# Will this change to a Trainium2 kernel pass its check?

The kernel runs 3 model parts in a row (ditl, santa, persimmon) on the 8 cores of one Trainium2 chip. It is written with Tile and Bass and kept as a source tree under src/, which a build step joins into one file. The check builds it, runs it in the instruction-level simulator with the race detector on, and compares the outputs with a reference. The source before the change passes.

## The change

~~~diff
--- a/src/persimmon/layer.py
+++ b/src/persimmon/layer.py
@@ -58,8 +58,15 @@
             values.sums(env, m, s, spread.pop())
     return step
 def collect(env):
-    m, steps = env.persimmon, (values.groups, values.mixes, lambda *args: None)
-    return lambda s, t: steps[t](env, m, s)
+    m = env.persimmon
+    def step(s, t):
+        if t in (0, 0.5, 1):
+            values.part(env, m, s, int(2 * t))
+        if t == 1:
+            values.weighted(env, m, s)
+        if t == 1.5:
+            values.mixes(env, m, s)
+    return step
 def mix(env, cc, slot):
     exchange.gather(cc, slot, env.persimmon.mixes[:], env.persimmon.mix[:], "R p k t -> S p R k t")
 def output(env, slot):
--- a/src/persimmon/values.py
+++ b/src/persimmon/values.py
@@ -2,7 +2,7 @@
 def sums(env, m, s, ready):
     nc, c, a = env.nc, env.consts, env.arena
     nc.tensor.wait_ge(s.dve.sem, ready)
-    ps, turned = a.bank(0), a.bank(2).bitcast(BF16)[0:64, 0:192]
+    ps, turned = a.bank(2), a.bank(3).bitcast(BF16)[0:64, 0:192]
     for h in range(4):
         nc.tensor.transpose(turned[:, 48 * h : 48 * h + 48], m.v[:, h, :], c.ident[0:48, 0:48])
     for i in range(9):
@@ -17,7 +17,7 @@
     by_pair = lambda ap: ap.rearrange("p (b h) -> p b h", h=4)
     s.dve.up(nc.vector.tensor_tensor(out=by_pair(m.vp[:]), in0=by_head(turned), in1=by_pair(m.vp[:]), op=MUL))
     s.free(s.pe, m.v, m.px, c.ident, c.ones)
-    s.free(s.dve, m.rec, m.vp, *a.banks(0, 2))
+    s.free(s.dve, m.rec, m.vp, *a.banks(2))
 def part(env, m, s, j):
     nc, o, v = env.nc, env.arena.bank(1), env.stream.get(f"c_v{j}")
     for g in range(8 * j, 8 * j + 8):
@@ -26,10 +26,8 @@
             last = nc.tensor.matmul(o[:, 16 * g : 16 * g + 16], v[:, g % 8, i * 128 : (i + 1) * 128], rhs, start=i == 0, stop=i == 3)
     s.pe.up(last)
     s.free(s.pe, v, m.px, env.arena.psum[1])
-def groups(env, m, s):
+def weighted(env, m, s):
     nc, o = env.nc, env.arena.bank(1)
-    for j in range(3):
-        part(env, m, s, j)
     nc.vector.wait_ge(s.pe.sem, s.pe.n)
     for rows in (slice(0, 64), slice(64, 128)):
         src = o[rows, 0:384].rearrange("p (g k n) -> p g k n", k=2, n=8)[:, :, rows.start // 64, :]
@@ -39,7 +37,7 @@
     s.free(s.dve, m.rec, m.vp, m.u, *env.arena.banks(0))
     m.mixed = s.dve.n
 def mixes(env, m, s):
-    nc, c, out = env.nc, env.consts, env.arena.bank(3)[:, 0:96]
+    nc, c, out = env.nc, env.consts, env.arena.bank(0)[:, 0:96]
     nc.tensor.wait_ge(s.dve.sem, m.mixed)
     for pair in range(2):
         for h in range(2):
@@ -48,5 +46,5 @@
     nc.scalar.wait_ge(s.pe.sem, s.pe.up(last))
     s.act.up(nc.scalar.copy(m.mix[:].rearrange("p r b -> p (r b)"), out))
     s.free(s.pe, m.u, c.stack)
-    s.free(s.act, m.mix, *env.arena.banks(2))
+    s.free(s.act, m.mix, *env.arena.banks(0))
 
--- a/src/santa/ffn.py
+++ b/src/santa/ffn.py
@@ -60,6 +60,8 @@
             def matmuls(bank):
                 for k in range(cfg.HID):
                     last = nc.tensor.matmul(bank, hids[k // 2][:, k % 2, t * 128 : (t + 1) * 128], ws[k // 2][:, k % 2, nb * 512 : (nb + 1) * 512], start=k == 0, stop=k == cfg.HID - 1)
+                    if between and k == 3:
+                        between(s, t - 0.5)
                 return last
             groups.run(matmuls, (nc.scalar, s.act, lambda bank: [nc.scalar.copy(part[:, t, :], bank)]))
             s.free(s.act, a.psum[groups.banks[t % 2]])
--- a/src/santa/layer.py
+++ b/src/santa/layer.py
@@ -31,6 +31,7 @@
         qkv.keys_values(env, m)
         exchange.settle(env, m.xt1)
         exchange.gather(cc, 1, m.kvs[:], m.kv[:], "R p k t -> S p R k t")
+        exchange.settle(env, m.kv)
         exchange.gather(cc, 2, m.xs0[:], m.xt0[:], "R p k i -> S p R k i")
         out.load(env, m)
         persimmon.load(env)
@@ -153,13 +154,16 @@
                     g(s, t) if callable(g) else g.get(t, lambda s: None)(s)
             return f
         down(env, cc, 0, 0, 2, 1, persimmon.score(env))
-        down(env, cc, 1, 0, 1, 2, steps({2: total((4,), 0, (0,), 4)}, persimmon.weigh(env)))
+        down(env, cc, 1, 0, 1, 2, steps({2: total((4, 5), 0, (0, 2), 4)}, persimmon.weigh(env)))
+        exchange.to_core_0(env, cc, *ready)
+        ready.clear()
+        for nb in (0, 2):
+            store(env, 0, nb)
         def go(env):
+            exchange.to_core_0(env, cc, *ready)
             persimmon.mix(env, cc, 3)
-            exchange.to_core_0(env, cc, *ready)
-            for nb in (0, 2, 1):
-                store(env, 0, nb)
-        down(env, cc, 2, 0, 3, 3, steps(persimmon.collect(env), {0: total((5,), 0, (2,), 5), 1: total((6,), 0, (1,), 4)}), go, last=True)
+            store(env, 0, 1)
+        down(env, cc, 2, 0, 3, 3, steps(persimmon.collect(env), {0: total((6,), 0, (1,), 5)}), go, last=True)
         late = [persimmon.output(env, 7)]
         warm.up(env, 4, 2, 0)
         late += add_up(env, (8,), 0, (3,), 1, 5, go=True)
~~~

## Review

The diff adds a new call between(s, t - 0.5) in ffn.py and, in src/santa/layer.py, adds a settle between two gathers and moves the sends to core 0 and the stores. This look starts from the ffn.py hunk: which banks does the down pass use, and when was between called before the change?

~~~text
$ cat -n src/santa/ffn.py | sed -n '30,100p'
30	        s.free(s.pe, m.h2s1a, m.h2s1b, *w_up(env))
31	        s.free(s.act, m.cols)
32	def gelu(env, m, s, g, n, bank, bias):
33	    out = getattr(m, f"hid{g}{n // 2}")[:, n % 2, :].rearrange("p (t s i) -> p s t i", t=3, s=8)
34	    return env.nc.scalar.activation(out, bank[:, 0:384].rearrange("p (s t i) -> p s t i", s=8, t=3), ACT.Gelu_apprx_tanh, bias=m.cols[:, bias + n : bias + n + 1])
35	def up(env, m, g, part, bias, steps={}):
36	    nc, a = env.nc, env.arena
37	    with section(env, f"b_up{g}{part}", part % 2) as s:
38	        groups = Groups(env, s, (4, 5))
39	        for n in (2 * part, 2 * part + 1):
40	            if n % 2 in steps:
41	                steps[n % 2](s)
42	            def matmuls(bank):
43	                for k in range(cfg.KT):
44	                    last = nc.tensor.matmul(bank[:, 0:384], weights(env, n, k), moving(m, g, k), start=k == 0, stop=k == cfg.KT - 1)
45	                return last
46	            groups.run(matmuls, (nc.scalar, s.act, lambda bank: [gelu(env, m, s, g, n, bank, bias)]))
47	            s.free(s.act, a.psum[4 + n % 2])
48	        if g == 0 and part == 3:
49	            nc.scalar.preload_act_table(ACT.Exp)
50	        env.stream.go(nc.tensor)
51	        s.free(s.pe, *tokens(m, g), *w_up(env))
52	        s.free(s.act, getattr(m, f"hid{g}{part}"), m.cols)
53	def down(env, m, g, nb, i, between=None):
54	    nc, a, hids = env.nc, env.arena, [getattr(m, f"hid{g}{i}") for i in range(4)]
55	    part = getattr(m, f"part{g}{nb % (4, 3)[g]}")
56	    ws = [env.stream.get(f"b_down{j}") for j in range(4)]
57	    with section(env, f"b_down{g}{nb}", i % 2) as s:
58	        groups = Groups(env, s, (6, 7) if i % 2 == 0 else (7, 6))
59	        for t in range(3):
60	            def matmuls(bank):
61	                for k in range(cfg.HID):
62	                    last = nc.tensor.matmul(bank, hids[k // 2][:, k % 2, t * 128 : (t + 1) * 128], ws[k // 2][:, k % 2, nb * 512 : (nb + 1) * 512], start=k == 0, stop=k == cfg.HID - 1)
63	                return last
64	            groups.run(matmuls, (nc.scalar, s.act, lambda bank: [nc.scalar.copy(part[:, t, :], bank)]))
65	            s.free(s.act, a.psum[groups.banks[t % 2]])
66	            out = s.act.n
67	            if between:
68	                between(s, t)
69	        env.stream.go(nc.tensor)
70	        s.free(s.pe, *hids, *ws)
71	        s.free(s.act, part, at=out)
72	    return part
73	def add_up(env, m, s, g, nbs, b, stats=None, go=False):
74	    nc, a, pair = env.nc, env.arena, nbs[0] % 2
75	    fold, ps, cols = env.consts.fold[:].rearrange("p t f -> p (t f)"), a.bank(b), slice(512 * pair, 512 * pair + 512)
76	    zs, y, x1 = [getattr(m, f"z{nb}") for nb in nbs], (m.ya, m.yb)[pair] if g else getattr(m, f"yo{nbs[0]}"), (m.x10, m.x11)[g]
77	    rows = slice(0, 128) if len(nbs) == 2 else slice(64 * (nbs[0] // 2), 64 * (nbs[0] // 2) + 64)
78	    if len(nbs) == 2:
79	        nc.tensor.matmul(ps, m.zeros[:], env.consts.blocks[0:1].rearrange("p b f -> p (b f)"), start=True, stop=False, skip_group_check=True)
80	    for t in range(3):
81	        f = fold[:, 48 * t : min(48 * t + 64, 144)]
82	        for nb, z in zip(nbs, zs):
83	            at = 64 * (nb // 2)
84	            last = nc.tensor.matmul(ps[at : at + f.shape[1]], f, z[:, t, :], start=t == 0 and len(nbs) == 1, stop=t == 2, skip_group_check=True)
85	    if go:
86	        env.stream.go(nc.tensor)
87	    nc.vector.wait_ge(s.pe.sem, s.pe.up(last))
88	    n = s.dve.up(nc.vector.tensor_tensor(out=y[rows], in0=ps[rows], in1=x1[rows, cols], op=ADD))
89	    s.free(s.dve, *a.banks(b))
90	    if stats is not None:
91	        nc.vector.wait_ge(s.dve.sem, n)
92	        s.dve.up(nc.vector.bn_stats(out=stats[rows, 6 * pair : 6 * pair + 6], in_=y[rows]))
93	        s.free(s.dve, stats)
94	    s.free(s.pe, *zs, env.consts.fold, *((m.zeros, env.consts.blocks) if len(nbs) == 2 else ()))
95	    s.free(s.dve, y, x1)
96	    return [y[64 * (nb // 2) : 64 * (nb // 2) + 48] for nb in nbs]
~~~

The down pass uses banks 6 and 7, and between ran after each group at t 0, 1 and 2; the change adds -0.5, 0.5 and 1.5 inside the matmuls. This look, from the layer.py hunk, asks: at which t do the persimmon steps of score, weigh and collect act?

~~~text
$ cat -n src/persimmon/layer.py | sed -n '1,80p'
1	from src.common import consts, exchange
2	from src.persimmon import keys, ln, out, plan, prepare, proj, scores, softmax, values, weights
3	from src.persimmon import rotate as turns
4	def load(env):
5	    m = env.persimmon = env.arena.table("c", plan.TABLE)
6	    prepare.load(env, m)
7	def coefficients(env):
8	    for t in (env.santa.ya, env.santa.yb, env.persimmon.work):
9	        env.nc.gpsimd.memset(t[:], 1.0)
10	    prepare.coefficients(env, env.persimmon)
11	    consts.ready_pool(env)
12	def turn_keys(env, ns, which, banks=(6, 7, 4, 5)):
13	    keys.turn(env, env.persimmon, ns, which, banks)
14	def load_projection(env, i):
15	    weights.projection(env, i)
16	def load_values(env, js):
17	    weights.values(env, js)
18	def load_output(env):
19	    weights.out(env)
20	def level(env):
21	    m = env.santa
22	    return lambda s: ln.level(env, env.persimmon, s, (m.ya, m.yb), m.pairs32)
23	def norm(env):
24	    return lambda s: ln.run(env, env.persimmon, s)
25	def share(env, cc, slot, slot2):
26	    m = env.persimmon
27	    exchange.scatter(cc, slot, m.hp[:], m.h[:].rearrange("p k t -> p (k t)"), "R (S i) f -> S (R i) f", i=16)
28	    exchange.gather(cc, slot2, m.hs[:].rearrange("p k t -> p (k t)"), m.hp[112:128, :], "R i f -> S (R i) f")
29	def share_rows(env, cc, slot):
30	    m, ys = env.persimmon, (env.santa.ya, env.santa.yb)
31	    exchange.from_core_7(env, cc, slot, m.xr[:], lambda r: ys[r // 2 % 2][64 * (r // 4) : 64 * (r // 4) + 48, (r % 2) * 256 : (r % 2 + 1) * 256])
32	    out.base(env, m)
33	def project(env):
34	    return lambda s, t: proj.run(env, env.persimmon, s) if t == 0 else None
35	def rotate(env):
36	    turns.run(env, env.persimmon)
37	def score(env):
38	    m, placed = env.persimmon, []
39	    def step(s, t):
40	        if t == 1:
41	            placed.append(turns.place(env, m, s))
42	            s.free(s.act, m.qm)
43	        if t == 2:
44	            placed.pop()()
45	            for j in range(3):
46	                scores.part(env, m, s, j)
47	            scores.free(env, m, s, 0, 2)
48	            env.nc.vector.wait_ge(s.dve.sem, s.dve.n)
49	            softmax.maxima(env, m, s)
50	    return step
51	def weigh(env):
52	    m, spread = env.persimmon, []
53	    def step(s, t):
54	        if t == 0:
55	            softmax.exponents(env, m, s)
56	            spread.append(softmax.spread(env, m, s))
57	        if t == 2:
58	            values.sums(env, m, s, spread.pop())
59	    return step
60	def collect(env):
61	    m, steps = env.persimmon, (values.groups, values.mixes, lambda *args: None)
62	    return lambda s, t: steps[t](env, m, s)
63	def mix(env, cc, slot):
64	    exchange.gather(cc, slot, env.persimmon.mixes[:], env.persimmon.mix[:], "R p k t -> S p R k t")
65	def output(env, slot):
66	    m = env.persimmon
67	    out.run(env, m)
68	    return slot, [m.ys[:, r, :] for r in range(8)], m.y[:], m.ys[:]
69	def finish(env):
70	    with exchange.on_core_0(env):
71	        env.nc.sync.dma_start(out=env.outs[2][:, :], in_=env.persimmon.ys[:].rearrange("p r f -> p (r f)"))
~~~

The lines of ffn.py left the callers unprinted. This look, from the hunks of santa/layer.py, asks: in what order are the gathers and settles issued?

~~~text
$ cat -n src/santa/layer.py | sed -n '1,80p'
1	from src.common import exchange, warm
2	from src.common.section import section
3	from src.common.types import ALL
4	from src.ditl import layer as ditl
5	from src.persimmon import layer as persimmon
6	from src.persimmon import weights as persimmon_weights
7	from src.santa import attention, ffn, fold, ln, out, plan, qkv, weights
8	def load(env):
9	    env.santa = env.arena.table("b", plan.TABLE)
10	    env.pack_b = fold.load(env, env.santa)
11	    out.build(env, env.santa)
12	    env.stream.pause()
13	    persimmon_weights.keys(env, (1, 2))
14	def early(env):
15	    nc, m = env.nc, env.santa
16	    env.pack_b.turn(nc, env.arena.bank(3), env.consts.ident)
17	    fold.bias(env, m)
18	def give(cc, slot, m, g, i):
19	    nb = out.ORDER[i]
20	    zs = [getattr(m, f"zo{g}{n}")[:] for n in out.ORDER[i - 1 : i + 1]] if i % 2 else None
21	    exchange.scatter(cc, slot + i // 2, getattr(m, f"zo{g}{nb}")[:], getattr(m, f"po{g}{nb}")[:], "R (S i) t f -> S (R i) t f", i=16, wait=i % 2 == 1, acquire=zs)
22	def attention_half(env):
23	    tc, m, x, c = env.tc, env.santa, env.ditl.y, env.consts
24	    landing = [m.xs0[:], m.xs1[:], m.kvs[:]] + [getattr(m, f"zo1{n}")[:] for n in range(4)]
25	    with tc.collective(replica_groups=ALL, shared_outs=landing, sems=5) as cc:
26	        warm.up(env, 2, 7)
27	        ln.first(env, m, x)
28	        exchange.gather(cc, 0, m.xs1[:], m.xt1[:], "R p k i -> S p R k i")
29	        env.pack_b.out(env.nc, m.cols[:], "b_q", "b_m")
30	        fold.bias_out(env, m)
31	        qkv.keys_values(env, m)
32	        exchange.settle(env, m.xt1)
33	        exchange.gather(cc, 1, m.kvs[:], m.kv[:], "R p k t -> S p R k t")
34	        exchange.gather(cc, 2, m.xs0[:], m.xt0[:], "R p k i -> S p R k i")
35	        out.load(env, m)
36	        persimmon.load(env)
37	        env.stream.behind(m.xt0, m.kv)
38	        weights.out(env)
39	        persimmon_weights.keys(env, (0,))
40	        persimmon.turn_keys(env, range(4, 12), 0)
41	        warm.up(env, 12, 3, 1)
42	        qkv.later(env, m)
43	        attention.run(env, m, out.Products(env, m, 1, (1, 3, 5)))
44	        for i in range(4):
45	            give(cc, 3, m, 1, i)
46	        env.stream.behind(*(getattr(m, f"po1{n}") for n in range(4)))
47	        weights.down(env, (0,))
48	    at = {name: env.pack_b.at[name][0] for name in env.pack_b.at}
49	    env.b_up, gains = at["b_up"], (at["g_m"], at["b_m"])
50	    landing = [getattr(m, f"zo0{n}")[:] for n in range(4)] + [m.h2s1a[:], m.h2s1b[:], m.h2s0[:], env.y0_all[:, :, :]]
51	    with tc.collective(replica_groups=ALL, shared_outs=landing, sems=6) as cc:
52	        rest, one, two = out.Products(env, m, 0, (6, 7)), ln.Second(env, m, 1, c.power3), ln.Second(env, m, 0, c.power4)
53	        out.sums(env, m, 1, 0, x, 1)
54	        with section(env, "b_ln2", 0) as s:
55	            out.add(env, m, s, 1, 1, x)
56	            one.spread(s)
57	            turns = iter((2, 2, 2, 0))
58	            one.level(s, lambda: rest.run(s, next(turns), dve=False))
59	            env.nc.tensor.wait_ge(s.dve.sem, s.dve.n)
60	            one.turn(s, gains)
61	            s.free(s.dve, *env.arena.banks(0))
62	            s.free(s.act, m.cols, *env.arena.banks(2))
63	            rest.free_own(s)
64	        exchange.gather(cc, 2, m.h2s1a[:], m.h21a[:], "R p k i -> S p R k i")
65	        exchange.settle(env, m.h21a)
66	        exchange.gather(cc, 5, m.h2s1b[:], m.h21b[:], "R p k i -> S p R k i")
67	        out.products(env, rest, 6, 1, (4, 5, 6, 7))
68	        persimmon.coefficients(env)
69	        persimmon.turn_keys(env, range(4), 0, (0, 1))
70	        out.add_bias(env, m, 1, 2, hold_pool=True)
71	        for i in range(4):
72	            give(cc, 0, m, 0, i)
73	        env.stream.behind(*(getattr(m, f"po0{n}") for n in range(4)))
74	        weights.down(env, range(1, 4))
75	        warm.up(env, 8, 7, 0)
76	        ffn.up_first(env, m, env.b_up)
77	        env.stream.pause()
78	        out.sums(env, m, 0, 0, x, 0)
79	        ditl.finish(env, cc, 4)
80	        with section(env, "b_ln2b", 1) as s:
~~~

Score places at t 1 and scores at t 2, weigh acts at t 0 and 2 with integer tests, so half steps skip them; the old collect ran groups at 0 and mixes at 1. Lines 1-80 stop before the second hunk of santa/layer.py. What do lines 81 on hold for total, steps, ready and the sends?

~~~text
$ cat -n src/santa/layer.py | sed -n '80,159p'
80	        with section(env, "b_ln2b", 1) as s:
81	            out.add(env, m, s, 0, 1, x)
82	            two.spread(s)
83	        ffn.up(env, m, 1, 2, env.b_up, {1: two.level})
84	        env.stream.pause()
85	        with section(env, "b_ln2c", 1) as s:
86	            two.turn(s, gains)
87	            s.free(s.dve, m.cols, *env.arena.banks(0))
88	            s.free(s.act, m.cols, *env.arena.banks(2))
89	        exchange.gather(cc, 3, m.h2s0[:], m.h20[:], "R p k i -> S p R k i")
90	        ffn.up(env, m, 1, 3, env.b_up)
91	        env.stream.pause()
92	        out.add_bias(env, m, 0, 4)
93	def down(env, cc, slot, g, nb, i, between=None, then=None, last=False):
94	    m = env.santa
95	    part = ffn.down(env, m, g, nb, i, between)
96	    if then:
97	        then(env)
98	    exchange.scatter(cc, slot, getattr(m, f"z{nb}")[:], part[:], "R (S i) t f -> S (R i) t f", i=16)
99	    if not last:
100	        env.stream.sent(part)
101	def add_up(env, slots, g, nbs, which, b, go=False):
102	    with section(env, f"b_sum{g}{nbs[0]}", which) as s:
103	        return sends(env, slots, g, nbs, ffn.add_up(env, env.santa, s, g, nbs, b, env.persimmon.work if g else None, go))
104	def sends(env, slots, g, nbs, ys):
105	    return [(slot, [env.y1[g][nb][r] for r in range(8)], y, env.y1[g][nb]) for slot, nb, y in zip(slots, nbs, ys)]
106	def store(env, g, nb):
107	    cols = slice(nb * 512, (nb + 1) * 512)
108	    with exchange.on_core_0(env):
109	        env.nc.sync.dma_start(out=env.outs[1][384 * g : 384 * g + 384, cols].rearrange("(r i) f -> r i f", i=48), in_=env.y1[g][nb])
110	def block_1(env):
111	    tc, m, stream = env.tc, env.santa, env.stream
112	    with tc.collective(replica_groups=ALL, shared_outs=[m.z0[:], m.z1[:], m.z2[:], m.z3[:]], sems=4) as cc:
113	        for i, nb in enumerate(out.ORDER):
114	            down(env, cc, i, 1, nb, i)
115	            ditl.store(env, i)
116	            if i:
117	                persimmon.load_projection(env, i - 1)
118	        ffn.up(env, m, 0, 0, env.b_up)
119	        stream.pause()
120	        ditl.store(env, 4)
121	        env.later += add_up(env, (1, 5), 1, (0, 2), 1, 6)
122	def block_0(env):
123	    tc, m, c, stream = env.tc, env.santa, env.persimmon, env.stream
124	    ready = []
125	    def total(slot, g, nbs, b, stats=None):
126	        return lambda s: ready.extend(sends(env, slot, g, nbs, ffn.add_up(env, m, s, g, nbs, b, stats)))
127	    with tc.collective(replica_groups=ALL, shared_outs=[c.hp[:], c.hs[:], c.xr[:], env.y1[1][:, :, :, :], m.z0[:]], sems=8) as cc:
128	        ffn.up(env, m, 0, 1, env.b_up, {1: total((2, 6), 1, (1, 3), 7, c.work)})
129	        stream.pause()
130	        ditl.store(env, 5)
131	        persimmon.load_values(env, (0,))
132	        ffn.up(env, m, 0, 2, env.b_up, {0: persimmon.level(env), 1: persimmon.norm(env)})
133	        stream.pause()
134	        persimmon.share(env, cc, 0, 7)
135	        exchange.to_core_0(env, cc, *env.later, *ready)
136	        ffn.up(env, m, 0, 3, env.b_up)
137	        stream.pause()
138	        stream.behind(c.h, c.hp)
139	        persimmon.load_values(env, (1, 2))
140	        persimmon.load_output(env)
141	        store(env, 1, 0)
142	        store(env, 1, 2)
143	        down(env, cc, 3, 0, 0, 0, persimmon.project(env), persimmon.rotate)
144	        persimmon.share_rows(env, cc, 4)
145	        store(env, 1, 1)
146	        store(env, 1, 3)
147	    landing = [m.z1[:], m.z2[:], m.z3[:], c.mixes[:], c.ys[:], env.y1[0][:, :, :, :]]
148	    with tc.collective(replica_groups=ALL, shared_outs=landing, sems=9) as cc:
149	        ready.clear()
150	        def steps(*fs):
151	            def f(s, t):
152	                for g in fs:
153	                    g(s, t) if callable(g) else g.get(t, lambda s: None)(s)
154	            return f
155	        down(env, cc, 0, 0, 2, 1, persimmon.score(env))
156	        down(env, cc, 1, 0, 1, 2, steps({2: total((4,), 0, (0,), 4)}, persimmon.weigh(env)))
157	        def go(env):
158	            persimmon.mix(env, cc, 3)
159	            exchange.to_core_0(env, cc, *ready)
~~~

Persimmon's score step ends in softmax and scores, and the changed file values.py takes banks 0, 1, 2 and 3. This look, from the second file of the diff, asks: which waits and frees stand on each bank in sums, part, weighted and mixes, and on which engine?

~~~text
$ cat -n src/persimmon/values.py | sed -n '1,60p'
1	from src.common.types import ADD, BF16, MUL
2	def sums(env, m, s, ready):
3	    nc, c, a = env.nc, env.consts, env.arena
4	    nc.tensor.wait_ge(s.dve.sem, ready)
5	    ps, turned = a.bank(0), a.bank(2).bitcast(BF16)[0:64, 0:192]
6	    for h in range(4):
7	        nc.tensor.transpose(turned[:, 48 * h : 48 * h + 48], m.v[:, h, :], c.ident[0:48, 0:48])
8	    for i in range(9):
9	        nc.tensor.matmul(ps[:, 0:192].rearrange("p (g n) -> p g n", n=8), c.ones[:], m.px[:, :, i, :], start=i == 0, stop=i == 8)
10	    last = nc.tensor.matmul(ps[:, 192:384].rearrange("p (g n) -> p g n", n=8), c.ones[:], m.px[:, :, 8, :], start=False, stop=True, skip_group_check=True)
11	    nc.vector.wait_ge(s.pe.sem, s.pe.up(last))
12	    n = s.dve.up(nc.vector.reciprocal(m.rec[:], ps[:, 0:192]))
13	    nc.vector.wait_ge(s.dve.sem, n)
14	    n = s.dve.up(nc.vector.tensor_tensor(out=m.vp[:], in0=ps[0:64, 192:384], in1=m.rec[0:64], op=MUL))
15	    nc.vector.wait_ge(s.dve.sem, n)
16	    by_head = lambda ap: ap.rearrange("p (h b) -> p b h", h=4)
17	    by_pair = lambda ap: ap.rearrange("p (b h) -> p b h", h=4)
18	    s.dve.up(nc.vector.tensor_tensor(out=by_pair(m.vp[:]), in0=by_head(turned), in1=by_pair(m.vp[:]), op=MUL))
19	    s.free(s.pe, m.v, m.px, c.ident, c.ones)
20	    s.free(s.dve, m.rec, m.vp, *a.banks(0, 2))
21	def part(env, m, s, j):
22	    nc, o, v = env.nc, env.arena.bank(1), env.stream.get(f"c_v{j}")
23	    for g in range(8 * j, 8 * j + 8):
24	        for i in range(4):
25	            rhs = m.px[:, g, 2 * i : 2 * i + 2, :].rearrange("p k n -> p (k n)")
26	            last = nc.tensor.matmul(o[:, 16 * g : 16 * g + 16], v[:, g % 8, i * 128 : (i + 1) * 128], rhs, start=i == 0, stop=i == 3)
27	    s.pe.up(last)
28	    s.free(s.pe, v, m.px, env.arena.psum[1])
29	def groups(env, m, s):
30	    nc, o = env.nc, env.arena.bank(1)
31	    for j in range(3):
32	        part(env, m, s, j)
33	    nc.vector.wait_ge(s.pe.sem, s.pe.n)
34	    for rows in (slice(0, 64), slice(64, 128)):
35	        src = o[rows, 0:384].rearrange("p (g k n) -> p g k n", k=2, n=8)[:, :, rows.start // 64, :]
36	        s.dve.up(nc.vector.tensor_tensor(out=m.u[rows].rearrange("p (g n) -> p g n", n=8), in0=src, in1=m.rec[rows].rearrange("p (g n) -> p g n", n=8), op=MUL))
37	    nc.vector.wait_ge(s.dve.sem, s.dve.n)
38	    s.dve.up(nc.vector.tensor_tensor(out=m.u[0:64], in0=m.u[0:64], in1=m.vp[:], op=ADD))
39	    s.free(s.dve, m.rec, m.vp, m.u, *env.arena.banks(0))
40	    m.mixed = s.dve.n
41	def mixes(env, m, s):
42	    nc, c, out = env.nc, env.consts, env.arena.bank(3)[:, 0:96]
43	    nc.tensor.wait_ge(s.dve.sem, m.mixed)
44	    for pair in range(2):
45	        for h in range(2):
46	            at = 2 * pair + h
47	            last = nc.tensor.matmul(out[64 * h : 64 * h + 64, 48 * pair : 48 * pair + 48], c.stack[:], m.u[:, at:192:4], start=True, stop=True)
48	    nc.scalar.wait_ge(s.pe.sem, s.pe.up(last))
49	    s.act.up(nc.scalar.copy(m.mix[:].rearrange("p r b -> p (r b)"), out))
50	    s.free(s.pe, m.u, c.stack)
51	    s.free(s.act, m.mix, *env.arena.banks(2))
~~~

The diff calls exchange.settle on m.kv between two exchange.gather calls that stay, and moves exchange.to_core_0. This look, from those names, asks: what do settle, gather, scatter and to_core_0 issue, on which queue, and what do they wait for or acquire?

~~~text
$ cat -n src/common/exchange.py | sed -n '1,80p'
1	from contextlib import contextmanager
2	from concourse import mybir
3	from concourse.replica_groups import get_cc_xor_peer_info
4	from src.common.types import CORES
5	class Due:
6	    total = {}
7	def _land(cc, slot, inc, wait, acquire, sources=()):
8	    key = (id(cc), slot)
9	    Due.total[key] = Due.total.get(key, 0) + inc
10	    if wait:
11	        cc.wait_inc(cc.sems[slot], Due.total.pop(key), acquire=acquire if isinstance(acquire, list) else [acquire], acquire_for_writing=list(sources))
12	def gather(cc, slot, dst, src, pattern, wait=True, acquire=None):
13	    inc = cc.remote_dma_broadcast_einops(dst, src, remote_sem=cc.sems[slot], repeat=pattern)
14	    _land(cc, slot, inc, wait, dst if acquire is None else acquire)
15	def scatter(cc, slot, dst, src, pattern, wait=True, acquire=None, **sizes):
16	    inc = cc.remote_dma_broadcast_einops(dst, src, remote_sem=cc.sems[slot], rearrange=pattern, sizes=sizes or None)
17	    _land(cc, slot, inc, wait, dst if acquire is None else acquire)
18	def settle(env, source):
19	    pool = env.nc.gpsimd
20	    with env.tc.tile_critical(name="settle", done={(env.settled, 1): [source[:]]}):
21	        pool.clobber_nop([pool.lower_ap(source[:])])
22	        pool.nop().then_inc(env.settled, 1)
23	def to_core_0(env, cc, *sends):
24	    for arm in env.tc.SwitchCoreId([mybir.EngineType.Pool], n=128):
25	        rank = arm.logical % CORES
26	        peers = [get_cc_xor_peer_info(arm.logical - rank + r, r, node_id_4=arm.node_id_4) for r in range(CORES)]
27	        to = peers[rank]
28	        for slot, dst, src, whole in sends:
29	            cc.remote_dma(dst[rank], src, remote_sem=cc.sems[slot], pid=to.peer_pid, routing_id=to.peer_routing_id, dma_engine_mask=to.peer_dma_mask)
30	            if rank == 0:
31	                cc.wait_inc(cc.sems[slot], sum(p.peer_dma_mask.bit_count() for p in peers), acquire=[whole])
32	def to_partner(env, cc, slot, dst, src):
33	    for arm in env.tc.SwitchCoreId([mybir.EngineType.Pool], n=128):
34	        to = get_cc_xor_peer_info(arm.logical, 1, node_id_4=arm.node_id_4)
35	        cc.remote_dma(dst, src, remote_sem=cc.sems[slot], pid=to.peer_pid, routing_id=to.peer_routing_id, dma_engine_mask=to.peer_dma_mask)
36	        cc.wait_inc(cc.sems[slot], to.peer_dma_mask.bit_count(), acquire=[dst])
37	def from_core_7(env, cc, slot, dst, src):
38	    for arm in env.tc.SwitchCoreId([mybir.EngineType.Pool], n=128):
39	        rank = arm.logical % CORES
40	        peers = [get_cc_xor_peer_info(arm.logical - rank + 7, 7 ^ r, node_id_4=arm.node_id_4) for r in range(CORES)]
41	        far = peers[0].peer_dma_mask
42	        for r, to in enumerate(peers if rank == 7 else ()):
43	            mask = far if to.peer_dma_mask == far else to.peer_dma_mask ^ far
44	            cc.remote_dma(dst, src(r), remote_sem=cc.sems[slot], pid=to.peer_pid, routing_id=to.peer_routing_id, dma_engine_mask=mask)
45	        cc.wait_inc(cc.sems[slot], far.bit_count(), acquire=[dst])
46	@contextmanager
47	def on_core_0(env):
48	    with env.tc.If(env.pid == 0):
49	        yield
~~~

Values.py shows sums formerly freed banks(0, 2) and now banks(2), with matmuls into 2 and transposes into 3 behind the dve count ready. From softmax in persimmon/layer.py: which banks do exponents and spread touch, on which engines, and is anything left unfreed or unordered against sums and part?

~~~text
$ cat -n src/persimmon/softmax.py | sed -n '1,60p'
1	from src.common.types import ACT, AX, MAX, MUL, SUB
2	from src.persimmon import config as cfg
3	def maxima(env, m, s):
4	    nc = env.nc
5	    near, turned, best, back = (m.small[:, i, :] for i in range(4))
6	    dve = lambda inst: nc.vector.wait_ge(s.dve.sem, s.dve.up(inst))
7	    dve(nc.vector.memset(near[:, 24:32], 0.0))
8	    dve(nc.vector.tensor_reduce(out=near[:, 0:24], in_=m.s9[:], axis=AX, op=MAX))
9	    dve(nc.vector.transpose(turned, near))
10	    dve(nc.vector.tensor_reduce(out=best[:, 0:2], in_=turned.rearrange("p (n s) -> p n s", n=2), axis=AX, op=MAX))
11	    dve(nc.vector.tensor_copy(turned.rearrange("p (n s) -> p n s", n=2), best[:, 0:2].unsqueeze(2).broadcast_to([128, 2, 16])))
12	    dve(nc.vector.transpose(back, turned))
13	    s.dve.up(nc.vector.tensor_tensor(out=m.e9[:], in0=m.s9[:], in1=back[:, 0:24].unsqueeze(2).broadcast_to([128, 24, 9]), op=SUB))
14	    s.free(s.dve, m.s9, m.small, m.e9)
15	def exponents(env, m, s):
16	    s.act.up(env.nc.scalar.activation(m.p9[:], m.e9[:], ACT.Exp, scale=cfg.SCALE))
17	    s.free(s.act, m.p9, m.e9)
18	def spread(env, m, s):
19	    nc, c = env.nc, env.consts
20	    nc.vector.wait_ge(s.act.sem, s.act.n)
21	    wide = m.p9[:, :, 0:8].unsqueeze(3).broadcast_to([128, 24, 8, 8])
22	    for half in range(2):
23	        g = slice(12 * half, 12 * half + 12)
24	        s.dve.up(nc.vector.tensor_tensor(out=m.px[:, g, 0:8, :], in0=wide[:, g], in1=c.eight[:].unsqueeze(1).unsqueeze(1).broadcast_to([128, 12, 8, 8]), op=MUL))
25	    s.dve.up(nc.vector.tensor_tensor(out=m.px[:, :, 8, :], in0=m.p9[:, :, 8:9].broadcast_to([128, 24, 8]), in1=c.first8[:].unsqueeze(1).broadcast_to([128, 24, 8]), op=MUL))
26	    s.free(s.dve, m.p9, m.px, c.eight, c.first8)
27	    return s.dve.n
~~~

The two-block total now calls add_up with g 0 and nbs (0, 2), so y becomes yo0 at rows 0 to 127 and uses zeros and blocks. From those names: where are yo0, yo2, z0, z2, zeros, x10, kv and env.settled placed or used?

~~~text
$ grep -rnE 'yo[0-9{]|zeros|settled|\bkv\b|blocks\b|"x10|"z[0-3]|\bx10|def banks?\b' src
src/ditl/plan.py:48:    "z0": ([8, 2048], BF16, A + 84 * KB),
src/ditl/plan.py:49:    "z1": ([8, 4096], BF16, A + 88 * KB),
src/ditl/attention.py:29:        return nc.vector.tensor_tensor(out=out, in0=src, in1=c.blocks[free : free + 64], op=MUL)
src/ditl/attention.py:81:        s.free(s.pe, m.q, m.k, m.v, m.pt, m.mw, m.mixq, c.ident, c.ones, c.blocks, *env.arena.banks(0))
src/ditl/attention.py:82:        s.free(s.dve, m.q, m.mw, m.mx, m.rec, m.mixq, c.blocks, *env.arena.banks(6, 7))
src/ditl/out.py:32:        s.free(s.pe, m.xn, c.ident, c.ones, c.blocks, *a.banks(2, 7))
src/common/warm.py:4:    return env.nc.tensor.matmul(env.arena.bank(bank), c.ones[:], c.blocks[:].rearrange("p b f -> p (b f)"), start=True, stop=True)
src/common/warm.py:17:        s.free(s.pe, c.ones, c.blocks, *env.arena.banks(bank))
src/common/arena.py:23:    def bank(self, i, n=1):
src/common/arena.py:25:    def banks(self, *which):
src/common/consts.py:7:    "blocks": ([P, 4, P], BF16, 512),
src/common/consts.py:38:            pick(out=c.blocks[lo : lo + 64, b, :], in_=c.ones[lo : lo + 64, :], pattern=[[0, P]], compare_op=eq, fill=0.0, base=-b, channel_multiplier=1)
src/common/env.py:7:        self.settled = tc.alloc_semaphore("settled")
src/common/exchange.py:20:    with env.tc.tile_critical(name="settle", done={(env.settled, 1): [source[:]]}):
src/common/exchange.py:22:        pool.nop().then_inc(env.settled, 1)
src/santa/layer.py:33:        exchange.gather(cc, 1, m.kvs[:], m.kv[:], "R p k t -> S p R k t")
src/santa/layer.py:37:        env.stream.behind(m.xt0, m.kv)
src/santa/plan.py:19:    "kv": ([128, 2, 96], BF16, A + 42 * KB),
src/santa/plan.py:35:    "zeros": ([1, 128], BF16, A + 27 * KB + 768),
src/santa/plan.py:40:    "x10": ([128, 1024], F32, A + 16 * KB),
src/santa/plan.py:55:    **{f"yo{i}": ([128, 512], BF16, A + (24 + i) * KB) for i in range(4)},
src/santa/ln.py:24:        s.free(s.pe, c.ident, m.xn, c.ones, c.blocks, *a.banks(7))
src/santa/ln.py:34:        x1, xn = ((m.x10, m.xn20), (m.x11, m.xn21))[g]
src/santa/attention.py:84:        s.free(s.pe, m.q, m.kt, m.v, m.p, m.pt, m.mixq, c.ident, c.causal_t, c.ones, c.blocks)
src/santa/ffn.py:76:    zs, y, x1 = [getattr(m, f"z{nb}") for nb in nbs], (m.ya, m.yb)[pair] if g else getattr(m, f"yo{nbs[0]}"), (m.x10, m.x11)[g]
src/santa/ffn.py:79:        nc.tensor.matmul(ps, m.zeros[:], env.consts.blocks[0:1].rearrange("p b f -> p (b f)"), start=True, stop=False, skip_group_check=True)
src/santa/ffn.py:94:    s.free(s.pe, *zs, env.consts.fold, *((m.zeros, env.consts.blocks) if len(nbs) == 2 else ()))
src/santa/qkv.py:15:                s.dve.up(nc.vector.tensor_scalar_add(m.kv[:, i, :], ps, bias))
src/santa/qkv.py:17:                s.act.up(nc.scalar.activation(m.kv[:, i, :], ps, ACT.Identity, bias=bias))
src/santa/qkv.py:19:        s.free(s.dve, m.kv, m.bias, *a.banks(4))
src/santa/qkv.py:20:        s.free(s.act, m.kv, m.bias, *a.banks(5))
src/santa/out.py:10:    nc.vector.memset(m.zeros[:], 0.0)
src/santa/out.py:62:    x1 = (m.x10, m.x11)[g]
src/santa/out.py:73:    nc, a, c, x1 = env.nc, env.arena, env.consts, (m.x10, m.x11)[g]
~~~

Softmax's lines name no PSUM bank, and the grep puts zeros at A + 27 KB + 768, memset once in santa/out.py line 10; the change reads it later, at down 2. From that grep line: what is the full table, with units, around zeros, yo0 and kv?

~~~text
$ cat -n src/santa/plan.py | sed -n '1,80p'
1	from src.common.types import BF16, F32, KB
2	A = 4 * KB
3	T = A + 196 * KB
4	SLOTS = [A + (100 + 8 * i) * KB for i in range(12)]
5	TABLE = {
6	    "wf": ([128, 8, 512], BF16, A + 44 * KB),
7	    "ga": ([128, 2, 2, 8], BF16, A + 58 * KB + 512),
8	    "ga32": ([128, 2, 2, 8], F32, A + 58 * KB + 576),
9	    "fold": ([128, 2, 256], F32, A + 59 * KB),
10	    "rows": ([44, 128], BF16, A + 43 * KB),
11	    "cols": ([128, 44], F32, T + 6688),
12	    "bias": ([128, 4], F32, T + 6880),
13	    "work": ([128, 64], F32, A + 8 * KB),
14	    "brow": ([128, 1024], BF16, A),
15	    "xn": ([128, 1024], BF16, A + 6 * KB),
16	    **{f"xt{g}": ([128, 8, 48], BF16, A + 40 * KB + 768 * g) for g in range(2)},
17	    "xs0": ([128, 8, 8, 48], BF16, A + 12 * KB),
18	    "xs1": ([128, 8, 8, 48], BF16, A + 18 * KB),
19	    "kv": ([128, 2, 96], BF16, A + 42 * KB),
20	    "kvs": ([128, 8, 2, 96], BF16, A + 64 * KB),
21	    "q": ([128, 2, 768], BF16, A + 28 * KB),
22	    "kt": ([128, 768], BF16, A + 31 * KB),
23	    "vt": ([128, 768], BF16, A + 32 * KB + 512),
24	    "v": ([128, 6, 128], BF16, A + 34 * KB),
25	    "p": ([128, 3, 768], BF16, A + 18 * KB),
26	    "pt": ([128, 2, 768], BF16, A + 24 * KB),
27	    "mixq": ([128, 2, 128], BF16, A + 67 * KB),
28	    "nm": ([128, 12], F32, A + 67 * KB + 512),
29	    "sums": ([128, 12], F32, A + 67 * KB + 576),
30	    "rec": ([128, 12], F32, A + 67 * KB + 640),
31	    "mix0": ([128, 2, 384], BF16, A + 3 * KB + 512),
32	    "mix1": ([128, 2, 384], BF16, A + 2 * KB),
33	    "pairs32": ([128, 128], F32, A + 27 * KB),
34	    "pairs16": ([128, 128], BF16, A + 27 * KB + 512),
35	    "zeros": ([1, 128], BF16, A + 27 * KB + 768),
36	    **{f"po1{i}": ([128, 3, 512], BF16, SLOTS[5 + i // 2] + i % 2 * 3 * KB) for i in range(4)},
37	    **{f"po0{i}": ([128, 3, 512], BF16, A + (18, 21, 28, 31)[i] * KB) for i in range(4)},
38	    **{f"zo{g}{i}": ([128, 3, 512], BF16, SLOTS[8 + 2 * g + i // 2] + i % 2 * 3 * KB) for g in range(2) for i in range(4)},
39	    "x11": ([128, 1024], F32, A + 12 * KB),
40	    "x10": ([128, 1024], F32, A + 16 * KB),
41	    "xn21": ([128, 1024], BF16, A + 36 * KB),
42	    "xn20": ([128, 1024], BF16, A + 2 * KB),
43	    "h21a": ([128, 10, 48], BF16, A + 24 * KB),
44	    "h21b": ([128, 6, 48], BF16, A + 24 * KB + 960),
45	    "h20": ([128, 16, 48], BF16, A + 25 * KB + 512),
46	    "h2s1a": ([128, 8, 10, 48], BF16, A + 40 * KB),
47	    "h2s1b": ([128, 8, 6, 48], BF16, A + 47 * KB + 512),
48	    "h2s0": ([128, 8, 16, 48], BF16, A + 52 * KB),
49	    **{f"hid{g}{i}": ([128, 2, 384], BF16, A + (28 + 6 * g) * KB + 1536 * i) for g in range(2) for i in range(4)},
50	    **{f"part1{i}": ([128, 3, 512], BF16, (A + 20 * KB, SLOTS[11], SLOTS[11] + 3 * KB)[i]) for i in range(3)},
51	    **{f"part0{i}": ([128, 3, 512], BF16, A + (52 + 3 * i) * KB) for i in range(4)},
52	    **{f"z{i}": ([128, 3, 512], BF16, A + (64 + 3 * i) * KB) for i in range(4)},
53	    "ya": ([128, 512], BF16, A + 5 * KB),
54	    "yb": ([128, 512], BF16, A + 6 * KB),
55	    **{f"yo{i}": ([128, 512], BF16, A + (24 + i) * KB) for i in range(4)},
56	}
~~~

The zeros tile of 256 bytes lies at A + 27 KB + 768, and persimmon/layer.py lines 4-6 place a second table from plan.TABLE in the same arena. From that name: which persimmon tiles cover these bytes or those of yo0?

~~~text
$ cat -n src/persimmon/plan.py | sed -n '1,70p'
1	from src.common.types import BF16, F32, KB
2	A = 4 * KB
3	T = A + 196 * KB
4	TABLE = {
5	    "xn": ([128, 1024], BF16, A + 34 * KB),
6	    "h": ([128, 16, 48], BF16, A + 38 * KB),
7	    "hs": ([128, 16, 48], BF16, A + 40 * KB),
8	    "hp": ([128, 768], BF16, A + 41 * KB + 512),
9	    "t": ([128, 768], F32, A),
10	    "qkv": ([48, 2, 4, 64], F32, A),
11	    "qd": ([48, 4, 2, 64], BF16, A + 3 * KB),
12	    "v": ([48, 4, 64], BF16, A + 39 * KB + 512),
13	    "rot": ([48, 2, 4, 64], F32, A + 26 * KB),
14	    "t2": ([48, 2, 4, 64], F32, A + 10 * KB),
15	    "sel": ([128, 192, 8], F32, A + 40 * KB),
16	    "px": ([128, 24, 9, 8], BF16, A + 46 * KB),
17	    "rec": ([128, 192], F32, A + 50 * KB),
18	    "u": ([128, 192], BF16, A + 51 * KB),
19	    "vp": ([64, 192], F32, A + 34 * KB),
20	    "mixes": ([128, 8, 2, 48], BF16, A + 36 * KB + 512),
21	    "ys": ([48, 8, 256], BF16, A + 20 * KB),
22	    "bias": ([48, 3, 256], BF16, T),
23	    "base": ([48, 256], F32, T + 1536),
24	    "xr": ([48, 256], BF16, T + 2560),
25	    "bo": ([48, 256], BF16, T + 3072),
26	    "y": ([48, 256], BF16, T + 2560),
27	    "qm": ([128, 24, 2, 8], BF16, T + 4096),
28	    "s9": ([128, 24, 9], F32, T + 4864),
29	    "p9": ([128, 24, 9], BF16, T + 5728),
30	    "e9": ([128, 24, 9], F32, A + 34 * KB + 768),
31	    "small": ([128, 4, 32], F32, A + 35 * KB + 608),
32	    "mix": ([128, 2, 48], BF16, A + 9 * KB + 256),
33	    "gb": ([128, 2, 16], BF16, A + 9 * KB + 448),
34	    "gains": ([48, 2, 64], BF16, A + 9 * KB + 512),
35	    "angle": ([48, 2, 16], BF16, A + 9 * KB + 768),
36	    "cf": ([48, 2, 64], F32, T + 3584),
37	    "sf": ([48, 2, 32], F32, A + 8 * KB + 512),
38	    "work": ([128, 32], F32, A + 8 * KB + 768),
39	    "power": ([128, 2], F32, T + 6912 + 160),
40	    "ss": ([48, 24], F32, A + 9 * KB),
41	    "newc": ([48, 2, 4, 16], F32, T + 6176),
42	}
~~~

The tables answer: rot is 2 * 4 * 64 * 4 = 2048 bytes from A + 26 KB, ending at 28 KB, over zeros at 27 KB + 768 to 28 KB. From persimmon.rotate, called in down 0: is rot written there over those last 256 bytes, before down 2?

~~~text
$ cat -n src/persimmon/rotate.py | sed -n '1,60p'
1	from src.common.section import section
2	from src.common.types import ADD, AX, BF16, MUL, POW
3	from src.persimmon import config as cfg
4	def run(env, m):
5	    nc, c, n = env.nc, env.consts, cfg.ROPE
6	    v, rot, t2 = m.qkv[:], m.rot[:], m.t2[:]
7	    coef = lambda t, w: t[:].unsqueeze(2).broadcast_to([48, 2, 4, w])
8	    dve, tt = lambda s, inst: nc.vector.wait_ge(s.dve.sem, s.dve.up(inst)), nc.vector.tensor_tensor
9	    ss, r, dot = m.ss[:, 0:8], m.ss[:, 8:16], m.ss[:, 16:20]
10	    by_head = lambda ap: ap.rearrange("p i h d -> p (i h) d")
11	    with section(env, "c_rotate") as s:
12	        dve(s, tt(out=t2, in0=v, in1=v, op=MUL))
13	        dve(s, nc.vector.tensor_reduce(out=ss, in_=by_head(t2), axis=AX, op=ADD))
14	        k = s.dve.up(nc.vector.tensor_scalar(out=ss, in0=ss, scalar1=1.0 / cfg.DH, scalar2=cfg.EPS, op0=MUL, op1=ADD))
15	        nc.gpsimd.wait_ge(s.dve.sem, k)
16	        s.pool.up(nc.gpsimd.tensor_tensor(out=r, in0=ss, in1=c.minus_half[0:48].broadcast_to([48, 8]), op=POW))
17	        s.dve.up(tt(out=rot, in0=v, in1=coef(m.cf, 64), op=MUL))
18	        s.dve.up(tt(out=t2[:, :, :, 0:n], in0=v[:, :, :, n : 2 * n], in1=coef(m.sf, 2 * n)[:, :, :, 0:n], op=MUL))
19	        dve(s, tt(out=t2[:, :, :, n : 2 * n], in0=v[:, :, :, 0:n], in1=coef(m.sf, 2 * n)[:, :, :, n : 2 * n], op=MUL))
20	        dve(s, tt(out=rot[:, :, :, 0 : 2 * n], in0=rot[:, :, :, 0 : 2 * n], in1=t2[:, :, :, 0 : 2 * n], op=ADD))
21	        nc.vector.wait_ge(s.pool.sem, s.pool.n)
22	        q4 = rot[:, 0].unsqueeze(2).broadcast_to([48, 4, 2, 64])
23	        s.dve.up(tt(out=m.qd[:], in0=q4, in1=r[:, 0:4].unsqueeze(2).unsqueeze(3).broadcast_to([48, 4, 2, 64]), op=MUL))
24	        dve(s, tt(out=t2[:, 0], in0=rot[:, 0], in1=rot[:, 1], op=MUL))
25	        dve(s, nc.vector.tensor_reduce(out=dot, in_=t2[:, 0], axis=AX, op=ADD))
26	        dve(s, tt(out=dot, in0=dot, in1=r[:, 0:4], op=MUL))
27	        dve(s, tt(out=dot, in0=dot, in1=r[:, 4:8], op=MUL))
28	        shape = [48, 2, 4, 16]
29	        wide = c.parity[:].unsqueeze(2).unsqueeze(3).broadcast_to(shape)
30	        s.dve.up(tt(out=m.newc[:], in0=dot.unsqueeze(1).unsqueeze(3).broadcast_to(shape), in1=wide, op=MUL))
31	        s.free(s.dve, m.qkv, m.rot, m.t2, m.ss, m.qd, m.newc, m.cf, m.sf, c.parity)
32	        s.free(s.pool, m.ss, c.minus_half)
33	def place(env, m, s):
34	    nc, c, a = env.nc, env.consts, env.arena
35	    t, ps = a.bank(0).bitcast(BF16)[:, 0:192].rearrange("p (h b) -> p h b", h=4), a.bank(2)[:, 0:24]
36	    for h in range(4):
37	        last = nc.tensor.transpose(t[:, h, :], m.qd[:, h].rearrange("p a d -> p (a d)"), c.ident[0:48, 0:48])
38	    k = s.pe.up(last)
39	    k2 = s.pe.up(nc.tensor.matmul(ps, m.newc[:].rearrange("p b h s -> p (b h s)"), c.pairs[:], start=True, stop=True))
40	    for i, (eng, up, copy) in enumerate(((nc.vector, s.dve, nc.vector.tensor_copy), (nc.scalar, s.act, nc.scalar.copy))):
41	        rows = slice(64 * i, 64 * i + 64)
42	        eng.wait_ge(s.pe.sem, k)
43	        out = m.qm[rows, :, i, :].rearrange("p g (b h) -> p g b h", b=2)
44	        up.up(copy(out, t[rows].rearrange("p h (g b) -> p g b h", b=2)))
45	    nc.vector.wait_ge(s.pe.sem, k2)
46	    s.dve.up(nc.vector.tensor_copy(m.s9[:, :, 8], ps))
47	    s.free(s.pe, m.qd, m.newc, c.ident, c.pairs)
48	    placed = (s.dve.n, s.act.n)
49	    return lambda: (nc.tensor.wait_ge(s.dve.sem, placed[0]), nc.tensor.wait_ge(s.act.sem, placed[1]))
~~~

The tables showed rot over the zeros bytes; what happens to a tile whose place is taken depends on the arena, whose banks method the grep put at src/common/arena.py line 25. How are two tables kept over the same bytes, and which banks does banks(2) name?

~~~text
$ cat -n src/common/arena.py | sed -n '1,60p'
1	from src.common.types import F32, KB, P
2	SLAB = 207 * KB
3	BANK = 512
4	class Arena:
5	    def __init__(self, nc, stack):
6	        self.nc = nc
7	        self.base = -(-nc.sbuf_base // 32) * 32
8	        self.slab = stack.enter_context(nc.sbuf_tensor("slab", [P, SLAB // 4], F32))
9	        assert nc.sbuf_base == self.base + SLAB
10	        pairs = [nc.alloc_psum_tensor(f"pair{i}", [P, 2, BANK], F32) for i in range(2)]
11	        self.psum = [pairs[0], pairs[0], pairs[1], pairs[1], *(nc.alloc_psum_tensor(f"bank{i}", [P, 1, BANK], F32) for i in range(4, 8))]
12	    def place(self, name, shape, dtype, at):
13	        size = 4 if dtype == F32 else 2
14	        for d in shape[1:]:
15	            size *= d
16	        assert at % 32 == 0 and at + size <= SLAB, (name, at, size)
17	        return self.nc.alloc_sbuf_tensor_at(name, list(shape), dtype, offset=self.base + at)
18	    def table(self, layer, rows):
19	        out = Table()
20	        for name, (shape, dtype, at) in rows.items():
21	            setattr(out, name, self.place(f"{layer}_{name}", shape, dtype, at))
22	        return out
23	    def bank(self, i, n=1):
24	        return self.psum[i][:, :, :] if n == 2 else self.psum[i][:, i % 2 if i < 4 else 0, :]
25	    def banks(self, *which):
26	        return list({id(self.psum[i]): self.psum[i] for i in which}.values())
27	class Table:
28	    pass
~~~

Arena.py lines 10, 11 and 17 show fixed placement, with banks 0 and 1 as one object and 2 and 3 as another, so banks(2) frees both. Does the run report the stale zeros bytes, which rotate.py line 17 overwrites through rot before the two-block total at down 2? The settle on kv remains open, since the waits on env.settled were not read.

## Verdict

1. The change merges the totals of blocks 0 and 2 at down 2, moves their sends earlier, splits the persimmon values work over half steps, swaps PSUM banks and settles kv.
2. Banks: sums now uses 2 and 3, and part, weighted and mixes use 0 and 1. Arena.py lines 10-11 make each pair one object, so the frees match. Softmax.py names no bank; exponents and spread leave none behind. Mixes waits for m.mixed, and its copy waits for PE.
3. Sends: the scatter into z2, with its wait_inc, is issued in down 1, ahead of the total in down 2; the one into z1 is issued in down 2, ahead of the total in down 3. Each ready list is filled before its to_core_0. No cycle is seen.
4. The settle on kv adds one count to env.settled; its waiting side was not read, so this stays open, with lower weight.
5. Main risk: nbs (0, 2) makes add_up enter the two-block path, and ffn.py line 79 reads m.zeros as a matmul operand. Before the change the g 0 totals had one block each and skipped it.
6. Zeros covers A + 27 KB + 768 to A + 28 KB. Persimmon rot starts at A + 26 KB and has 2 * 4 * 64 * 4 = 2048 bytes, ending at A + 28 KB, on partitions 0-47, including the partition of zeros. Both plans set A to 4 KB.
7. Rotate.py line 17 writes all of rot after down 0, before down 2. The grep shows one memset of zeros, santa/out.py line 10. The matmul therefore reads bytes that belong to rot: a bad read.

Forecast: bad read.

## The check

~~~text
tile_stack_ditl_santa_persimmon.py: 50 modules, 2122 lines
E   concourse.bass_interp.WorkerFailure: Worker process crashed during simulation: 1 (exit code 1), 2 (exit code 1), 3 (exit code 1), 4 (exit code 1), 5 (exit code 1), 6 (exit code 1), 7 (exit code 1), 8 (exit code 1)
E   Worker 1 raised RuntimeError: Attempt to read data for sbuf tensor timed_kernel/b_zeros_1616 (id: 123) accessed memory that's potentially conflicting with
E     - timed_kernel/c_rot_2648 (debug: Some(OpDebugInfo(OpDebugInfoData { op_name: None, tensorizer_id: None, filename: Some("tile_stack_ditl_santa_persimmon.py"), lineno: Some(36), bass_funcname: Some("common_arena__Arena.place"), kernel_name: Some("test_tile_stack_ditl_santa_persimmon:timed_kernel"), 
E    [len(self.mem_ids) = 230]
E   caused by RuntimeError: in instruction I-5767: OpDebugInfo(OpDebugInfoData { op_name: None, tensorizer_id: None, filename: Some("tile_stack_ditl_santa_persimmon.py"), lineno: Some(1691), bass_funcname: Some("santa_ffn__add_up"), kernel_name: Some("test_tile_stack_ditl_santa_persimmon:timed_kernel"), 
E   (The other workers' errors are in this exception's `raised`, and on stderr.)
1 failed
~~~

## Finding the cause

The output confirms that add_up reads b_zeros where c_rot was written last; it does not settle the open question on kv. One cure is a new place for rot or zeros. From Arena.place: which lines of src/ditl set offsets in KB, and do any lie at A + 24 KB to A + 28 KB?

~~~text
$ grep -rnE 'KB|arena\.place|\.place\(' src/ditl
src/ditl/plan.py:1:from src.common.types import BF16, F32, KB
src/ditl/plan.py:2:A = 4 * KB
src/ditl/plan.py:5:    "x1": ([128, 1024], F32, A + 2 * KB),
src/ditl/plan.py:6:    "xn": ([128, 1024], BF16, A + 6 * KB),
src/ditl/plan.py:7:    "work": ([128, 64], F32, A + 8 * KB),
src/ditl/plan.py:8:    "own": ([128, 32], F32, A + 8 * KB + 256),
src/ditl/plan.py:9:    "cond": ([1, 128], BF16, A + 40 * KB),
src/ditl/plan.py:10:    "th": ([1, 128], F32, A + 41 * KB),
src/ditl/plan.py:11:    "srow": ([1, 128], BF16, A + 42 * KB),
src/ditl/plan.py:12:    "sc": ([128, 1], BF16, A + 8 * KB + 448),
src/ditl/plan.py:13:    "cols": ([128, 48], F32, A + 8 * KB + 480),
src/ditl/plan.py:14:    "bmod": ([128, 64], F32, A + 8 * KB + 672),
src/ditl/plan.py:15:    "rows": ([64, 128], BF16, A + 9 * KB + 32),
src/ditl/plan.py:16:    "part0": ([16, 128], BF16, A + 9 * KB + 288),
src/ditl/plan.py:17:    "part1": ([32, 128], BF16, A + 9 * KB + 544),
src/ditl/plan.py:18:    "y": ([128, 1024], BF16, A + 10 * KB),
src/ditl/plan.py:19:    "pt": ([128, 2, 8, 512], BF16, A + 12 * KB),
src/ditl/plan.py:20:    "xs0": ([128, 8, 8, 64], BF16, A + 12 * KB),
src/ditl/plan.py:21:    "xs1": ([128, 8, 8, 64], BF16, A + 20 * KB),
src/ditl/plan.py:22:    **{f"hid{i}": ([128, 8, 128], BF16, A + (28 + 2 * i) * KB) for i in range(4)},
src/ditl/plan.py:23:    "wf": ([128, 3, 8, 128], BF16, A + 28 * KB),
src/ditl/plan.py:24:    "xt": ([128, 2, 8, 64], BF16, A + 34 * KB),
src/ditl/plan.py:25:    "sh": ([128, 8], BF16, A + 36 * KB),
src/ditl/plan.py:26:    "bm1": ([128, 2, 8], BF16, A + 36 * KB + 32),
src/ditl/plan.py:27:    "qkb": ([128, 2], F32, A + 36 * KB + 64),
src/ditl/plan.py:28:    "b3": ([1, 3, 128], BF16, A + 36 * KB + 128),
src/ditl/plan.py:29:    "vrow": ([1, 128], BF16, A + 36 * KB + 896),
src/ditl/plan.py:30:    "brow": ([128, 1024], BF16, A + 76 * KB),
src/ditl/plan.py:31:    "q": ([128, 2, 2, 8, 64], BF16, A + 44 * KB),
src/ditl/plan.py:32:    "k": ([128, 2, 2, 8, 64], BF16, A + 48 * KB),
src/ditl/plan.py:33:    "v": ([128, 8, 2, 65], BF16, A + 52 * KB),
src/ditl/plan.py:34:    "mw": ([128, 4, 128], BF16, A + 54 * KB + 256),
src/ditl/plan.py:35:    "mixq": ([128, 8, 128], BF16, A + 55 * KB + 256),
src/ditl/plan.py:36:    "rec": ([128, 4, 4], F32, A + 57 * KB + 256),
src/ditl/plan.py:37:    "mx": ([128, 2, 4], F32, A + 57 * KB + 320),
src/ditl/plan.py:38:    "mix0": ([128, 512], BF16, A + 58 * KB),
src/ditl/plan.py:39:    "mix1": ([128, 512], BF16, A + 59 * KB),
src/ditl/plan.py:40:    "mixes": ([128, 8, 2, 64], BF16, A + 60 * KB),
src/ditl/plan.py:41:    "h2": ([128, 8, 128], BF16, A + 62 * KB),
src/ditl/plan.py:42:    "h2p": ([128, 8, 128], BF16, A + 64 * KB),
(48 lines in all)
~~~

The first listing covers src/ditl; the consts, environment and weight slots may be placed elsewhere. From the same name: which lines of src/common place tiles, and at which offsets?

~~~text
$ grep -rnE 'KB|\.place\(|\.table\(|y0_all|y1\b|\.bytes' src/common
src/common/arena.py:1:from src.common.types import F32, KB, P
src/common/arena.py:2:SLAB = 207 * KB
src/common/arena.py:21:            setattr(out, name, self.place(f"{layer}_{name}", shape, dtype, at))
src/common/stream.py:1:from src.common.types import BF16, KB
src/common/stream.py:2:SLOT = 8 * KB
src/common/stream.py:4:RING = 104 * KB
src/common/stream.py:5:CACHE = 80 * KB
src/common/stream.py:31:        t = self.env.arena.place(f"w_{name}", shape, BF16, at)
src/common/consts.py:2:from src.common.types import ADD, AX, BF16, F32, KB, P, POW
src/common/consts.py:4:    **{f"power{i}": ([P, 2], F32, 207 * KB - 256 + 32 * i) for i in range(5)},
src/common/consts.py:24:    nc, c = env.nc, env.arena.table("const", TABLE)
src/common/env.py:10:        self.y0_all = self.nc.dram_tensor("y0_all", [8, 128, 1024], BF16)
src/common/env.py:11:        self.y1 = [self.nc.dram_tensor(f"y1_{g}", [4, 8, 48, 512], BF16) for g in range(2)]
src/common/types.py:15:KB = 1024
~~~

After the two offset listings, the uses of the tiles near A + 25 KB matter, since rot would cover them if moved down. From the plan names h20, h21, pairs32, pairs16, rot and yo: which lines of src use them?

~~~text
$ grep -rnE 'h20|h21[ab]|pairs32|pairs16|m\.rot|yo|y0_all|\.y1\b|persimmon\.table|memset' src
src/ditl/layer.py:27:    env.nc.vector.memset(m.v[:], 1.0)
src/ditl/layer.py:84:    exchange.to_core_0(env, cc, (slot, [env.y0_all[r] for r in range(8)], m.y[:], env.y0_all[:, :, :]))
src/ditl/layer.py:89:        env.nc.sync.dma_start(out=rows.rearrange("i r f -> r i f")[:, :, cols], in_=env.y0_all[:, p : p + n, cols])
src/ditl/qkv.py:11:        nc.vector.memset(m.q[lo : lo + 64, h], 0.0)
src/ditl/qkv.py:12:        nc.vector.memset(m.k[lo : lo + 64, h], 1.0)
src/ditl/qkv.py:13:    nc.vector.memset(m.mw[:], 0.0)
src/common/consts.py:27:    nc.gpsimd.memset(c.ones32[:], 1.0)
src/common/consts.py:29:    nc.gpsimd.memset(c.ones[:], 1.0)
src/common/consts.py:31:    nc.gpsimd.memset(c.minus_half[:], -0.5)
src/common/consts.py:40:        nc.gpsimd.memset(mask[:], 0.0)
src/common/consts.py:42:    nc.gpsimd.memset(c.fold[:], 0.0)
src/common/env.py:10:        self.y0_all = self.nc.dram_tensor("y0_all", [8, 128, 1024], BF16)
src/common/env.py:11:        self.y1 = [self.nc.dram_tensor(f"y1_{g}", [4, 8, 48, 512], BF16) for g in range(2)]
src/santa/layer.py:51:    landing = [getattr(m, f"zo0{n}")[:] for n in range(4)] + [m.h2s1a[:], m.h2s1b[:], m.h2s0[:], env.y0_all[:, :, :]]
src/santa/layer.py:65:        exchange.gather(cc, 2, m.h2s1a[:], m.h21a[:], "R p k i -> S p R k i")
src/santa/layer.py:66:        exchange.settle(env, m.h21a)
src/santa/layer.py:67:        exchange.gather(cc, 5, m.h2s1b[:], m.h21b[:], "R p k i -> S p R k i")
src/santa/layer.py:90:        exchange.gather(cc, 3, m.h2s0[:], m.h20[:], "R p k i -> S p R k i")
src/santa/layer.py:106:    return [(slot, [env.y1[g][nb][r] for r in range(8)], y, env.y1[g][nb]) for slot, nb, y in zip(slots, nbs, ys)]
src/santa/layer.py:110:        env.nc.sync.dma_start(out=env.outs[1][384 * g : 384 * g + 384, cols].rearrange("(r i) f -> r i f", i=48), in_=env.y1[g][nb])
src/santa/layer.py:128:    with tc.collective(replica_groups=ALL, shared_outs=[c.hp[:], c.hs[:], c.xr[:], env.y1[1][:, :, :, :], m.z0[:]], sems=8) as cc:
src/santa/layer.py:148:    landing = [m.z1[:], m.z2[:], m.z3[:], c.mixes[:], c.ys[:], env.y1[0][:, :, :, :]]
src/santa/plan.py:33:    "pairs32": ([128, 128], F32, A + 27 * KB),
src/santa/plan.py:34:    "pairs16": ([128, 128], BF16, A + 27 * KB + 512),
src/santa/plan.py:43:    "h21a": ([128, 10, 48], BF16, A + 24 * KB),
src/santa/plan.py:44:    "h21b": ([128, 6, 48], BF16, A + 24 * KB + 960),
src/santa/plan.py:45:    "h20": ([128, 16, 48], BF16, A + 25 * KB + 512),
src/santa/plan.py:55:    **{f"yo{i}": ([128, 512], BF16, A + (24 + i) * KB) for i in range(4)},
src/santa/ln.py:35:        norm.level(self.nc, s, xn[:], norm.chunks(x1), self.w, 2, cfg.EPS, c.minus_half, self.power, m.pairs32, self.env.arena.bank(0), idle)
src/santa/ln.py:36:        s.free(s.pe, m.pairs32)
src/santa/ln.py:41:        xn, (first, second) = (m.xn21, (m.h21a, m.h21b)) if g else (m.xn20, (m.h20, m.h20))
src/santa/ln.py:51:                    out = (m.h21b[:, k - 5 + 3 * h, :] if b else m.h21a[:, k + 5 * h, :]) if g else m.h20[:, tile, :]
src/santa/ffn.py:78:    zs, y, x1 = [getattr(m, f"z{nb}") for nb in nbs], (m.ya, m.yb)[pair] if g else getattr(m, f"yo{nbs[0]}"), (m.x10, m.x11)[g]
src/santa/out.py:10:    nc.vector.memset(m.zeros[:], 0.0)
src/santa/out.py:14:        nc.vector.tensor_scalar_mul(m.pairs32[rows].rearrange("p (b f) -> p b f", b=2), wide(c.ident32), 0.5)
src/santa/out.py:15:        nc.vector.tensor_copy(m.pairs16[rows].rearrange("p (b f) -> p b f", b=2), wide(c.ident))
src/santa/out.py:51:    nc.tensor.matmul(ps, m.pairs16[own], x[own, cols], start=True, stop=False, skip_group_check=True)
src/santa/out.py:64:    s.free(s.pe, m.pairs16, x, m.brow, c.ones, c.fold, *zs)
src/persimmon/layer.py:9:        env.nc.gpsimd.memset(t[:], 1.0)
src/persimmon/layer.py:22:    return lambda s: ln.level(env, env.persimmon, s, (m.ya, m.yb), m.pairs32)
(44 lines in all)
~~~

The tables read put h20, h21a, h21b, pairs32, pairs16, the yo tiles, santa pt and ditl pt and xs1 at or near A + 25 KB; the ditl list was cut at 40 of 48 lines. Does rot at A + 25 KB leave zeros intact for the merged total, and does the kernel then pass?

The message names a read of b_zeros where c_rot potentially conflicts, in add_up. That is src/santa/ffn.py line 79, which takes m.zeros as a matmul operand when nbs has two blocks. Santa/plan.py line 35 puts zeros at A + 27 KB + 768, 256 bytes; persimmon/plan.py line 13 puts rot at A + 26 KB, 2048 bytes, so it ends at A + 28 KB and covers them. Out.py line 10 sets zeros once; rotate.py line 17 writes rot after down 0. Before the change the last two-block total ran in up 1 of block_0, ahead of rot. The new line total((4, 5), 0, (0, 2), 4) reads zeros at down 2, after it. Moving rot to A + 25 KB ends it at A + 27 KB, over h20, h21b, santa pt and ditl pt and xs1, all likely dead by then, and over yo1 and yo2: yo1 is written at down 3 and yo2 has no writer since the merge.

~~~diff
--- a/src/persimmon/plan.py
+++ b/src/persimmon/plan.py
@@ -10,7 +10,7 @@
     "qkv": ([48, 2, 4, 64], F32, A),
     "qd": ([48, 4, 2, 64], BF16, A + 3 * KB),
     "v": ([48, 4, 64], BF16, A + 39 * KB + 512),
-    "rot": ([48, 2, 4, 64], F32, A + 26 * KB),
+    "rot": ([48, 2, 4, 64], F32, A + 25 * KB),
     "t2": ([48, 2, 4, 64], F32, A + 10 * KB),
     "sel": ([128, 192, 8], F32, A + 40 * KB),
     "px": ([128, 24, 9, 8], BF16, A + 46 * KB),
~~~

The bad read of zeros should go away, and the merged total of blocks 0 and 2 should get true zeros. The kernel likely passes. The remaining doubt is the settle on kv, whose waiting side was not read, and the work that now runs inside the down matmul groups.

~~~text
tile_stack_ditl_santa_persimmon.py: 50 modules, 2122 lines
Relative error of output 0 in the simulator: 2.430e-03
Relative error of output 1 in the simulator: 4.882e-03
Relative error of output 2 in the simulator: 5.131e-03
1 passed
~~~

## Why

The merged total((4, 5), 0, (0, 2), 4) at down 2 takes the two-block path of add_up, where src/santa/ffn.py line 79 reads m.zeros. Zeros occupies A + 27 KB + 768 to A + 28 KB; rot occupied A + 26 KB to A + 28 KB, over it. The memset in src/santa/out.py line 10 came before src/persimmon/rotate.py line 17 wrote rot, and no later memset of zeros is shown. The first run stopped in add_up on a read of b_zeros potentially conflicting with c_rot. With rot at A + 25 KB as the sole edit, the check passed.

In these runs, the read of a tile set once failed when another tile's write to its bytes came between, and held when no such write did.

Read before the verdict: src/santa/ffn.py:30-100, src/persimmon/layer.py:1-80, src/santa/layer.py:1-80, src/santa/layer.py:80-159, src/persimmon/values.py:1-60, src/common/exchange.py:1-80, src/persimmon/softmax.py:1-60, src/santa/plan.py:1-80, src/persimmon/plan.py:1-70, src/persimmon/rotate.py:1-60, src/common/arena.py:1-60.
